# Will this change to a Trainium2 kernel pass its check?

The kernel runs 3 model parts in a row (t5enc, olmod, granited) on the 8 cores of one Trainium2 chip. It is written with Tile and Bass and kept as a source tree under src/, which a build step joins into one file. The check builds it, runs it in the instruction-level simulator with the race detector on, and compares the outputs with a reference. The source before the change passes.

## The change

~~~diff
--- a/src/common/exchange.py
+++ b/src/common/exchange.py
@@ -41,14 +41,14 @@
     def scatter(self, key, dst, src, pattern):
         self.send(key, dst, src, pattern, how="rearrange")
         self.arrive(key, [dst])
-    def to_rank0(self, key, place, src, pieces=1, last=True, acquire=()):
+    def to_rank0(self, key, place, src, acquire=()):
         sem = self._sem(key)
         for rank, target, masks in per_core(self.tc, ENG.Pool):
             self.cc.remote_dma(
                 place(rank), src, remote_sem=sem, pid=target.pnc, routing_id=target.rid, dma_engine_mask=masks[rank]
             )
-            if rank == 0 and last:
-                self.cc.wait_inc(sem, pieces * sum(m.bit_count() for m in masks), acquire=list(acquire))
+            if rank == 0:
+                self.cc.wait_inc(sem, sum(m.bit_count() for m in masks), acquire=list(acquire))
     def forget_own_send(self, key, inst):
         for trigger in self.sent[key]:
             forget(
--- a/src/common/memory.py
+++ b/src/common/memory.py
@@ -20,7 +20,7 @@
     "t5enc last attention": (4, 5, 6, 7, 3),
     "t5enc ffn": (0, 1, 2, 3, 4, 5, 6, 7),
     "olmod transposes": (5, 6, 7),
-    "olmod": (3, 4, 0, 1, 2),
+    "olmod": (0, 3, 4, 1, 2),
     "granited keys": (5, 6, 7, 4),
     "granited": (0, 1, 2, 3),
 }
--- a/src/granited/config.py
+++ b/src/granited/config.py
@@ -10,7 +10,7 @@
 KTW = 264
 LANES = {0: 8}
 PIECE = 512
-O_BEHIND = (4, 0, 0)
+O_BEHIND = (7, 0, 0)
 HOLDS = {24: 1, 42: 2, 49: 3, 55: 4, 68: 5, 77: 6, 87: 7, 96: 8, 108: 9}
 SPEC = {
     "g_m": (None, EVERY),
--- a/src/olmod/config.py
+++ b/src/olmod/config.py
@@ -22,7 +22,7 @@
 NT = 4
 NR = NG // NT
 NEG = -(2.0**100)
-AHEAD = 6
+AHEAD = 4
 WARM_A, WARM_B, WARM_Z, WARM_X = 28, 27, 12, 3
 EARLY, SHORT, LANES, PIECE = 4, 512, 5, 2 * KIB
 SPEC = {
--- a/src/schedule.py
+++ b/src/schedule.py
@@ -20,10 +20,10 @@
 """
 FEED_FORWARD = """
     F01 X2 F02 F03 X3 O4 O5 X4 F04 X5 olmod.allocate olmod.load_qkv G1 olmod.rows G2
-    olmod.load_keys:2 D0 G3 olmod.load_keys:4 D1 I0 olmod.x W0 G4 olmod.load_keys:5 I1 W1 G5
-    olmod.load_keys:7 olmod.load_values:9 olmod.masks olmod.tables D2 olmod.turn_x D3 W2
-    olmod.queries D4 W3 olmod.squares olmod.rotate olmod.new_values D5 W4 olmod.no_keys
-    olmod.load_keys:12 olmod.load_values:12 olmod.load_output W5
+    olmod.load_keys:2 D0 G3 olmod.load_keys:4 D1 I0 olmod.x W0 G4 olmod.load_keys:5 olmod.turn_x
+    I1 W1 olmod.queries G5 olmod.squares olmod.load_keys:7 olmod.load_values:9 olmod.masks
+    olmod.tables D2 D3 W2 W3 olmod.rotate D4 olmod.new_values D5 olmod.no_keys
+    olmod.load_keys:12 olmod.load_values:12 olmod.load_output W4 W5
 """
 OLMOD = """
     keys load_gate_up values load_down granited.allocate granited.vectors
--- a/src/t5enc/down.py
+++ b/src/t5enc/down.py
@@ -1,48 +1,49 @@
 from src.common.base import ENG, P
 from src.common.routes import on_rank0
 from src.t5enc.config import DC, N_HID, NF, NT
-from src.t5enc.plan import hid_view, out_view
-def down(L, i, lo, hi):
+from src.t5enc.plan import hid_view, out_pair, out_view
+def down(L, i):
     nc = L.nc
     bank, hid = L.ring.bank(), hid_view(L, i)
-    for m in range(lo // P, hi // P):
+    for m in range(DC // P):
         nc.tensor.matmul(
             bank[:, m * P : (m + 1) * P],
             L.xyraw[:, m, i * P : (i + 1) * P],
             L.const.ident[:],
-            start=(m == lo // P),
+            start=(m == 0),
             stop=False,
             skip_group_check=True,
         )
     for k in range(8 * NF):
         r, j = divmod(k, NF)
         mm = nc.tensor.matmul(
-            bank[:, lo:hi],
+            bank[:, 0:DC],
             hid[:, r, j * P : (j + 1) * P],
-            L.w_d[:, k, lo:hi],
+            L.w_d[:, k, :],
             start=False,
             stop=(k == 8 * NF - 1),
             skip_group_check=True,
         )
         L.ex.forget_own_send(("hid", i), mm)
-    if i == NT - 1 and hi == DC:
-        nc.vector.tensor_copy(L.outp[i % 2][:, lo:hi], bank[:, lo:hi])
+    src = L.outp[i // 2 % 2][:, i % 2, :]
+    if i == NT - 1:
+        nc.vector.tensor_copy(src, bank[:, 0:DC])
     else:
-        nc.scalar.copy(L.outp[i % 2][:, lo:hi], bank[:, lo:hi])
-def pieces(i):
-    return [(0, DC)] if i < NT - 1 else [(0, P), (P, DC)]
-def send_out(L, i, lo, hi):
-    src, dst = L.outp[i % 2][:, lo:hi], out_view(L, i)
+        nc.scalar.copy(src, bank[:, 0:DC])
+def send_out(L, i):
     if i < NT - N_HID:
-        L.ex.send(("out", i), dst[:, :, lo:hi], src)
-    else:
-        L.ex.to_rank0(
-            ("out", i), lambda r: dst[:, r, lo:hi], src, pieces=len(pieces(i)), last=(hi == DC), acquire=[dst]
-        )
+        L.ex.send(("out", i), out_view(L, i), L.outp[0][:, i, :])
+    elif i % 2:
+        dst = out_pair(L, i - 1)
+        src = L.outp[i // 2 % 2][:].rearrange("p n c -> p (n c)")
+        L.ex.to_rank0(("out", i), lambda r: dst[:, r, :], src, acquire=[dst])
 def arrive_out(L, i):
     L.ex.arrive(("out", i), [out_view(L, i)], hold=True)
 def store_out(L, i):
     rows = L.out[i * P : (i + 1) * P, :].rearrange("p (r c) -> p r c", r=8)
-    engine, queue = (ENG.SP, L.nc.sync) if i < NT - N_HID else (ENG.Pool, L.nc.gpsimd)
-    on_rank0(L.tc, engine, lambda: queue.dma_start(out=rows, in_=out_view(L, i)))
+    if i < NT - N_HID:
+        on_rank0(L.tc, ENG.SP, lambda: L.nc.sync.dma_start(out=rows, in_=out_view(L, i)))
+    else:
+        pair = out_pair(L, i - i % 2).rearrange("p r (n c) -> p n r c", n=2)
+        on_rank0(L.tc, ENG.Pool, lambda: L.nc.gpsimd.dma_start(out=rows, in_=pair[:, i % 2]))
 
--- a/src/t5enc/plan.py
+++ b/src/t5enc/plan.py
@@ -55,7 +55,7 @@
     L.gl = [z(f"gl{n}", [P]) for n in range(3)]
     L.rb2 = [z(f"rb2_{n}", [P], F32) for n in range(2)]
     L.hid = [z(f"hid{n}", [NF * P]) for n in range(3)]
-    L.outp = [z(f"outp{n}", [DC]) for n in range(2)]
+    L.outp = [z(f"outp{n}", [2, DC]) for n in range(2)]
     L.sst = [z(f"sst{n}", [8 * 32]) for n in range(2)]
     L.ssq2, L.rstd2, L.split2 = z("ssq2", [8 * NT], F32), z("rstd2", [NT], F32), z("split2", [2 * NT])
     L.ssq = [sums(f"ssq_in{n}", [8 * 32 * len(group)]) for n, group in enumerate(SSQ_GROUPS)]
@@ -66,7 +66,8 @@
     L.ring = a.banks("t5enc attention")
 def block(L):
     free = [L.land[:, 0 : XT_O // 2], L.scratch[:, SCRATCH // 2 - 16 :]]
-    return Block([*free, *(t[:] for t in (*L.xy, *L.ssq))], 4 * NT + len(SSQ_GROUPS) + 1)
+    outs = NT - N_HID + N_HID // 2
+    return Block([*free, *(t[:] for t in (*L.xy, *L.ssq))], 3 * NT + outs + len(SSQ_GROUPS) + 1)
 def next_landing(L, n):
     return cut(L.ssq[0], 0, [n], F32)[0:N_CORES]
 def mix_view(L, i):
@@ -77,6 +78,8 @@
     return cut(L.land, HID_O[i % N_HID], [8, NF * P])
 def out_view(L, i):
     return cut(L.scratch, OUT_O + 4 * KIB * i, [8, DC])
+def out_pair(L, i):
+    return cut(L.scratch, OUT_O + 4 * KIB * i, [8, 2 * DC])
 def out_rows(L, n):
     return out_view(L, 0)[0:n].rearrange("b r c -> b (r c)")
 def ssq_group(i):
--- a/src/t5enc/steps.py
+++ b/src/t5enc/steps.py
@@ -105,9 +105,8 @@
         if i + 1 < NT:
             stats.ffn_row_on_pool(L, i + 1)
     def project(i):
-        for cols in down.pieces(i):
-            down.down(L, i, *cols)
-            down.send_out(L, i, *cols)
+        down.down(L, i)
+        down.send_out(L, i)
     return {
         "F": lambda ij: up(*divmod(ij, 10)),
         "G": unit,
~~~

## Review

The diff widens outp in src/t5enc/plan.py and adds out_pair over the scratch tile, so the memory of both tiles decides a first hazard. Where are scratch, outp and the out views placed?

~~~text
$ cat -n src/t5enc/plan.py | sed -n '1,80p'
1	from src.common.arena import cut
2	from src.common.base import F32, KIB, N_CORES, P
3	from src.common.exchange import Block
4	from src.t5enc.config import (
5	    DC, DH, FC, HEADS, KT_D, N_HID, N_PB, N_PT, N_SN, N_XY, NF, NT, SSQ_GROUPS, STRIP, T, D,
6	)
7	WK_O, XT_O, WQ_O, WV_O = 0, 8 * KIB, 32 * KIB, 40 * KIB
8	MIX_O = 0
9	HID_O = (24 * KIB, 34 * KIB, 0, 10 * KIB)
10	XYRAW_O = 44 * KIB
11	LAND = 48 * KIB
12	SN_O = 0
13	PB_O = SN_O + N_SN * T * 4
14	PT_O = PB_O + N_PB * T * 2
15	OUT_O = 0
16	JUNK_O = PT_O
17	SCRATCH = PT_O + N_PT * T * 2
18	def allocate(L):
19	    a = L.arena
20	    e, f = a.zone("e"), a.zone("f")
21	    L.land, L.scratch = e("land", [LAND // 2]), f("scratch", [SCRATCH // 2])
22	    L.w_qkv = [cut(L.land, o, [KT_D, DC]) for o in (WQ_O, WK_O, WV_O)]
23	    L.xt, L.xyraw = cut(L.land, XT_O, [KT_D, T]), cut(L.land, XYRAW_O, [2, T])
24	    L.junk = cut(L.scratch, JUNK_O, [D])
25	    x, xy = a.zone("b"), a.zone("b")
26	    L.x = [x(f"x{i}", [D]) for i in range(NT)]
27	    L.xy = [xy(f"xy{i}", [16 * P]) for i in range(NT)]
28	    weights, down = a.zone("d"), a.zone("c")
29	    L.w_g, L.w_u = weights("w_g", [KT_D, FC]), weights("w_u", [KT_D, FC])
30	    L.w_d = down("w_d", [8 * NF, DC])
31	    attention(L, a.zone("a"))
32	    strips, ffn = a.zone("g"), a.zone("g")
33	    L.bias = [strips(f"bias{h}", [STRIP]) for h in range(HEADS)]
34	    feed_forward(L, ffn, a.zone("h"))
35	def attention(L, z):
36	    L.w_o = z("w_o", [KT_D, DC])
37	    L.qt, L.kt = z("qt", [2, T]), z("kt", [2, T])
38	    L.rb = z("rb", [T], F32)
39	    L.xs, L.xres = z("xs", [NT, DC]), z("xres", [2, T])
40	    L.mixq = [z(f"mixq{n}", [DC]) for n in range(2)]
41	    L.mixt = [z(f"mixt{n}", [2 * P]) for n in range(2)]
42	    L.xyp = [z(f"xyp{n}", [2 * P]) for n in range(N_XY)]
43	    L.sq = [z(f"sq{n}", [2 * P]) for n in range(N_XY)]
44	    L.ssqcol = [z(f"ssqcol{n}", [32]) for n in range(2)]
45	    L.ssqrow = [z(f"ssqrow{n}", [32 * len(group)]) for n, group in enumerate(SSQ_GROUPS)]
46	    L.v = z("v", [NT, HEADS, DH + 1])
47	    L.flip = z("flip", [P])
48	    L.g_a, L.g_af, L.g_m = z("g_a", [KT_D]), z("g_af", [KT_D], F32), z("g_m", [2])
49	    L.ssx, L.rstd, L.split = z("ssx", [NT], F32), z("rstd", [NT], F32), z("split", [2 * NT])
50	    L.nmax = z("nmax", [2 * 2 * NT], F32)
51	    L.rinv = z("rinv", [NT, HEADS], F32)
52	    L.mhalf = z("mhalf", [1], F32)
53	def feed_forward(L, z, sums):
54	    L.gu = [z(f"gu{n}", [2 * P]) for n in range(3)]
55	    L.gl = [z(f"gl{n}", [P]) for n in range(3)]
56	    L.rb2 = [z(f"rb2_{n}", [P], F32) for n in range(2)]
57	    L.hid = [z(f"hid{n}", [NF * P]) for n in range(3)]
58	    L.outp = [z(f"outp{n}", [DC]) for n in range(2)]
59	    L.sst = [z(f"sst{n}", [8 * 32]) for n in range(2)]
60	    L.ssq2, L.rstd2, L.split2 = z("ssq2", [8 * NT], F32), z("rstd2", [NT], F32), z("split2", [2 * NT])
61	    L.ssq = [sums(f"ssq_in{n}", [8 * 32 * len(group)]) for n, group in enumerate(SSQ_GROUPS)]
62	    L.colf, L.rowf = sums("colf", [32], F32), sums("rowf", [32], F32)
63	def attention_banks(L):
64	    a = L.arena
65	    L.pt_bank, (L.o_bank,), L.s = a.fixed("t5enc exps"), a.fixed("t5enc products"), a.fixed("t5enc scores", 1024)
66	    L.ring = a.banks("t5enc attention")
67	def block(L):
68	    free = [L.land[:, 0 : XT_O // 2], L.scratch[:, SCRATCH // 2 - 16 :]]
69	    return Block([*free, *(t[:] for t in (*L.xy, *L.ssq))], 4 * NT + len(SSQ_GROUPS) + 1)
70	def next_landing(L, n):
71	    return cut(L.ssq[0], 0, [n], F32)[0:N_CORES]
72	def mix_view(L, i):
73	    return cut(L.land, MIX_O + 4 * KIB * i, [8, 2 * P])
74	def xy_view(L, i):
75	    return L.xy[i][:].rearrange("p (r c) -> p r c", r=8)
76	def hid_view(L, i):
77	    return cut(L.land, HID_O[i % N_HID], [8, NF * P])
78	def out_view(L, i):
79	    return cut(L.scratch, OUT_O + 4 * KIB * i, [8, DC])
80	def out_rows(L, n):
~~~

The lines showed outp allocated from the zone passed as ffn, zone g, ahead of sst, and out views cut from scratch in zone f. The bank tuple of olmod changed in src/common/memory.py. Where do the zones begin and end, and what limits zone g?

~~~text
$ cat -n src/common/memory.py | sed -n '1,75p'
1	ALIGN = 256
2	ZONES = (
3	    ("shared", 2560),
4	    ("a", 35584),
5	    ("b", 24576),
6	    ("c", 20480),
7	    ("d", 40960),
8	    ("e", 49152),
9	    ("f", 24576),
10	    ("g", 11264),
11	    ("h", 3328),
12	)
13	BANK = 2048
14	BANKS = {
15	    "t5enc start": (3, 4, 5, 6, 7, 0, 1, 2),
16	    "t5enc exps": (0, 1),
17	    "t5enc products": (2,),
18	    "t5enc attention": (3,),
19	    "t5enc scores": (4, 6),
20	    "t5enc last attention": (4, 5, 6, 7, 3),
21	    "t5enc ffn": (0, 1, 2, 3, 4, 5, 6, 7),
22	    "olmod transposes": (5, 6, 7),
23	    "olmod": (3, 4, 0, 1, 2),
24	    "granited keys": (5, 6, 7, 4),
25	    "granited": (0, 1, 2, 3),
26	}
~~~

The lines gave zone g 11264 bytes and the bank tuple of olmod, which the diff reorders. How does the arena place tiles in zones, guard the limit, and take the first bank for a stage?

~~~text
$ cat -n src/common/arena.py | sed -n '1,80p'
1	from concourse import bass
2	from src.common.base import BF16, F32, P, bytes_of
3	from src.common.memory import ALIGN, BANK, BANKS, ZONES
4	class Arena:
5	    def __init__(self, sbuf, psum):
6	        self.sbuf, self.psum = sbuf, psum
7	        self.zones, at = {}, 0
8	        for name, size in ZONES:
9	            assert size % ALIGN == 0 or name == ZONES[-1][0], name
10	            self.zones[name] = (at, at + size)
11	            at += size
12	    def tile(self, name, shape, dtype, at):
13	        align = None if at % ALIGN else ALIGN
14	        return self.sbuf.tile(shape, dtype, name=name, offset=at, align_bytes=align)
15	    def zone(self, name, skip=0):
16	        lo, hi = self.zones[name]
17	        return Zone(self, lo + skip, hi)
18	    def bank(self, name, shape, dtype, n):
19	        return self.psum.tile(shape, dtype, name=name, offset=BANK * n)
20	    def banks(self, stage):
21	        return Ring(self.bank, BANKS[stage])
22	    def fixed(self, stage, columns=BANK // 4):
23	        return [self.bank(f"bank{n}", [P, columns], F32, n) for n in BANKS[stage]]
24	class Zone:
25	    def __init__(self, arena, lo, hi):
26	        self.arena, self.next, self.hi = arena, lo, hi
27	    def take(self, size):
28	        at = self.next
29	        self.next += -(-size // 32) * 32
30	        assert self.next <= self.hi, f"{self.next - self.hi} bytes too many"
31	        return at
32	    def __call__(self, name, shape, dtype=BF16, parts=P):
33	        return self.arena.tile(name, [parts, *shape], dtype, self.take(bytes_of(shape, dtype)))
34	    def slots(self, size, n):
35	        return [self.take(size) for _ in range(n)]
36	    def ring(self, shape, dtype=BF16, n=2):
37	        return Ring(self.arena.tile, self.slots(bytes_of(shape, dtype), n))
38	class Ring:
39	    def __init__(self, make, places):
40	        self.make, self.places, self.turn = make, list(places), 0
41	    def tile(self, shape, dtype, name):
42	        place = self.places[self.turn % len(self.places)]
43	        self.turn += 1
44	        return self.make(name, shape, dtype, place)
45	    def bank(self, name="bank"):
46	        return self.tile([P, BANK // 4], F32, name)
47	def cut(tile, offset, shape, dtype=BF16):
48	    flat = tile[:, offset // 2 : (offset + bytes_of(shape, dtype)) // 2]
49	    if dtype != BF16:
50	        flat = flat.bitcast(dtype)
51	    names = "abcd"[: len(shape)]
52	    if len(shape) == 1:
53	        return flat
54	    return flat.rearrange(f"p ({' '.join(names)}) -> p {' '.join(names)}", **dict(zip(names[1:], shape[1:])))
55	def backwards(ap):
56	    *outer, (step, n) = ap.ap
57	    return bass.AP(ap.tensor, ap.offset + (n - 1) * step, [*outer, [-step, n]])
~~~

The same memory lines name the zones and bank groups but no user of them. Which files place tiles in a zone or open a bank group?

~~~text
$ grep -rnE '\.zone\(|zone|\.banks\(|\.fixed\(|AHEAD|O_BEHIND|out_view|out_rows' src
src/olmod/config.py:25:AHEAD = 6
src/olmod/plan.py:15:    first, b, c, d, e = (a.zone(z) for z in "abcde")
src/olmod/plan.py:19:    assert c.next == d.next, "zone d follows c"
src/olmod/plan.py:24:    ring, spare = e.slots(KT, 4), a.zone("g")
src/olmod/plan.py:28:    masks(L, a.zone("h", 512))
src/olmod/plan.py:29:    late_tiles(L, a.zone("f"))
src/olmod/plan.py:30:    L.tp, L.ps = a.banks("olmod transposes"), a.banks("olmod")
src/olmod/steps.py:5:from src.olmod.config import AHEAD, DC, EPS, FH, NG, NT, WARM_A, WARM_B, WARM_X, WARM_Z
src/olmod/steps.py:17:        if g == AHEAD - 1:
src/schedule.py:43:        "olmod": olmod.steps(ol) | {"x": lambda: keep_rows(kit.nc, plan.out_rows(t5, OLMOD_ROWS), ol.xn[:])},
src/schedule.py:53:        t5.ring = arena.banks("t5enc last attention")
src/schedule.py:55:        t5.ring = arena.banks("t5enc ffn")
src/common/kit.py:9:        self.const = Constants(tc.nc, arena.zone("shared"))
src/common/arena.py:7:        self.zones, at = {}, 0
src/common/arena.py:10:            self.zones[name] = (at, at + size)
src/common/arena.py:15:    def zone(self, name, skip=0):
src/common/arena.py:16:        lo, hi = self.zones[name]
src/common/constants.py:4:    def __init__(self, nc, zone):
src/common/constants.py:6:        self.zeros = zone("zeros", [512])
src/common/constants.py:7:        self.ident, self.ident_f = zone("ident", [P]), zone("ident_f", [P], F32)
src/common/constants.py:8:        self.ones, self.ones_f = zone("ones", [P]), zone("ones_f", [P], F32)
src/granited/config.py:13:O_BEHIND = (4, 0, 0)
src/granited/plan.py:8:    a, b, c, d, e, f, g, h = (L.arena.zone(z) for z in "abcdefgh")
src/granited/plan.py:18:    L.pk, L.ps = L.arena.banks("granited keys"), L.arena.banks("granited")
src/granited/loads.py:6:from src.granited.config import HOLDS, LANES, LAYERS, O_BEHIND, OWN, PIECE
src/granited/loads.py:29:        if n == O_BEHIND[l]:
src/t5enc/down.py:4:from src.t5enc.plan import hid_view, out_view
src/t5enc/down.py:35:    src, dst = L.outp[i % 2][:, lo:hi], out_view(L, i)
src/t5enc/down.py:43:    L.ex.arrive(("out", i), [out_view(L, i)], hold=True)
src/t5enc/down.py:47:    on_rank0(L.tc, engine, lambda: queue.dma_start(out=rows, in_=out_view(L, i)))
src/t5enc/stats.py:14:def rows_of(L, col, out_rows):
src/t5enc/stats.py:18:            out_rows[:, 32 * q : 32 * q + 32], L.rowf[32 * q : 32 * q + 1, :], channels=P
src/t5enc/plan.py:20:    e, f = a.zone("e"), a.zone("f")
src/t5enc/plan.py:25:    x, xy = a.zone("b"), a.zone("b")
src/t5enc/plan.py:28:    weights, down = a.zone("d"), a.zone("c")
src/t5enc/plan.py:31:    attention(L, a.zone("a"))
src/t5enc/plan.py:32:    strips, ffn = a.zone("g"), a.zone("g")
src/t5enc/plan.py:34:    feed_forward(L, ffn, a.zone("h"))
src/t5enc/plan.py:65:    L.pt_bank, (L.o_bank,), L.s = a.fixed("t5enc exps"), a.fixed("t5enc products"), a.fixed("t5enc scores", 1024)
src/t5enc/plan.py:66:    L.ring = a.banks("t5enc attention")
(44 lines in all)
~~~

The arena showed a bump cursor in steps of 32 bytes with an assert at the zone end and no release; several zone cursors can overlay. The grep showed src/olmod/plan.py line 24 placing spare in zone g. Which olmod tiles share bytes with t5enc tiles in zones a and g?

~~~text
$ cat -n src/olmod/plan.py | sed -n '1,80p'
1	from src.common.arena import Ring
2	from src.common.base import BF16, F32, KIB, N_CORES, bytes_of
3	from src.common.exchange import Block
4	from src.common.memory import ALIGN
5	from src.olmod.config import (
6	    B, D, DC, FH, FL, GP, HC, HD, HL, NG, NJ, NJ1, NL, NR, NT, PAIRS, SG,
7	)
8	from src.olmod.rows import ROW
9	W = 8 * KIB
10	GROUP = 4 * KIB
11	KT = NJ * 128 * 2
12	def allocate(L):
13	    a = L.arena
14	    L.v_dram = L.nc.dram_tensor("v_new_rows", [B, NL], BF16)
15	    first, b, c, d, e = (a.zone(z) for z in "abcde")
16	    L.at_w = first.slots(W, 3)
17	    early_rows(L, first)
18	    keys, tail = b.slots(GROUP, 6), c.slots(GROUP, 5)
19	    assert c.next == d.next, "zone d follows c"
20	    L.at_keys = [*keys, d.take(GROUP), *tail]
21	    L.at_values = [*d.slots(GROUP, 9), *e.slots(GROUP, 3)]
22	    L.at_gate_up = [*keys[::2], *L.at_w[1:], tail[0], tail[2], tail[4]]
23	    landings(L, e)
24	    ring, spare = e.slots(KT, 4), a.zone("g")
25	    L.kt_ring = Ring(a.tile, [*ring, *spare.slots(KT, 2)])
26	    L.kt_new, L.r_qk = e("kt_new", [NG, GP, SG]), e("r_qk", [2, B], F32)
27	    L.v_new = spare("v_new", [NG, HD])
28	    masks(L, a.zone("h", 512))
29	    late_tiles(L, a.zone("f"))
30	    L.tp, L.ps = a.banks("olmod transposes"), a.banks("olmod")
31	def early_rows(L, z):
32	    L.xn = z("xn", [D], parts=B)
33	    L.row_b, L.row_g = z("row_b", [6, 128], parts=1), z("row_g", [2, NL], parts=1)
34	    L.rot = z("rot", [128], F32)
35	    L.xt = z("xt", [DC, B])
36	    L.sq = z("sq", [2 * HL, B])
37	    L.ss_mine = z("ss_mine", [2 * B], F32, parts=1)
38	    L.at_vn, L.at_qt = z.next, z.next + 2 * NL
39	    L.qkg, L.qk_rot = z("qkg", [2 * HL, B], F32), z("qk_rot", [2 * HL, B], F32)
40	def aligned(L, z, name, shape, dtype):
41	    return L.arena.tile(name, shape, dtype, z.take(-(-bytes_of(shape[1:], dtype) // ALIGN) * ALIGN))
42	def landings(L, z):
43	    tile = lambda name, width, dtype: aligned(L, z, name, [B, N_CORES, width], dtype)
44	    L.a_all, L.b_all = tile("a_all", NL, BF16), tile("b_all", ROW, F32)
45	    L.z_all, L.d_all = tile("z_all", NL, BF16), tile("d_all", ROW, F32)
46	    every = (L.a_all, L.b_all, L.z_all, L.d_all)
47	    L.block = Block([t[:] for t in every], len(every))
48	def masks(L, z):
49	    L.mask_a = z("mask_a", [NT, GP])
50	    L.qm = z("qm", [NR, NT, 32])
51	    L.mask_b = z("mask_b", [5, GP, SG])
52	    L.perm_f, L.perm = z("perm_f", [NR, NT, GP], F32), z("perm", [NR, NT, GP])
53	    L.cols = z("cols", [6], F32)
54	    L.eps = z("eps", [1], F32)
55	def late_tiles(L, z):
56	    sent = lambda name, width, dtype: aligned(L, z, name, [B, width], dtype)
57	    L.a_mine, L.b_mine = sent("a_mine", NL, BF16), sent("b_mine", ROW, F32)
58	    L.z_mine, L.d_mine = sent("z_mine", D, BF16), sent("d_mine", ROW, F32)
59	    L.mx, L.shift, L.sums = z("mx", [5], F32), z("shift", [1], F32), z("sums", [5], F32)
60	    L.e, L.et = z("e", [NJ1 * 128]), z("et", [NJ1, PAIRS])
61	    L.den, L.rden = z("den", [1], F32), z("rden", [PAIRS], F32)
62	    L.mixt = z("mixt", [HL, B])
63	    L.mt_all, L.x1t = z("mt_all", [DC, B]), z("x1t", [DC, B])
64	    L.gains = z("gains", [2, NL], parts=B)
65	    L.ss_a, L.r_a, L.diag = z("ss_a", [1], F32, B), z("r_a", [1], F32, B), z("diag", [B], parts=B)
66	    L.junk = [z(f"junk{n}", [128], parts=B) for n in range(2)]
67	    L.hid = [z(f"hid{k}", [HC], parts=B) for k in range(2)]
68	    L.hidt = [z(f"hidt{k}", [FH, B]) for k in range(2)]
69	    L.ss_m = z("ss_m", [1], F32, B)
70	def results(L):
71	    tile, at = L.arena.tile, L.at_values
72	    L.x1n = tile("x1n", [B, N_CORES, NL], F32, at[9])
73	    L.res = tile("res", [B, D], BF16, at[11])
74	    L.sg = tile("sg", [B, 2, FL // 2], F32, at[8])
~~~

The grep placed AHEAD in src/olmod/steps.py line 17, beside the group loop. What do turn_x, queries, squares and rotate call, and what does AHEAD trigger?

~~~text
$ cat -n src/olmod/steps.py | sed -n '1,75p'
1	from src.common.base import BF16
2	from src.common.constants import LN_EXP, SILU, preload
3	from src.common.matmul import idle
4	from src.olmod import attn, consts, down, loads, mlp, plan, qkv, residual
5	from src.olmod.config import AHEAD, DC, EPS, FH, NG, NT, WARM_A, WARM_B, WARM_X, WARM_Z
6	def warm(L, n, behind=None):
7	    idle(L.nc, L.tp.bank("ps_warm"), L.const.zeros, n, behind)
8	def tables(L):
9	    L.nc.vector.memset(L.eps[:], EPS)
10	    preload(L.nc, LN_EXP)
11	def cached_keys(L):
12	    L.kt = {}
13	    for g in range(NG):
14	        attn.keys_transpose(L, g)
15	        if g == 2:
16	            attn.open_scores(L)
17	        if g == AHEAD - 1:
18	            qkv.finish_qk(L)
19	            attn.scores(L, 0)
20	        if g == 2 * NT:
21	            attn.scores(L, 1)
22	    attn.scores(L, 2)
23	def cached_values(L):
24	    attn.softmax(L)
25	    attn.transpose_weights(L)
26	    for g in range(NG):
27	        attn.weighted_values(L, g)
28	        if g == 3:
29	            attn.denominators(L)
30	def mix(L):
31	    attn.mix_to_rows(L)
32	    consts.gains(L)
33	    warm(L, WARM_A)
34	def output(L):
35	    residual.output_projection(L)
36	    residual.residual_on_pe(L)
37	def first_residual(L):
38	    warm(L, WARM_B)
39	    warm(L, WARM_X, L.b_all[:].bitcast(BF16)[:, 0, :8])
40	    residual.first_residual(L)
41	def hidden(L):
42	    preload(L.nc, SILU)
43	    residual.first_residual_rows(L)
44	    mlp.gate_up(L, 0, range(DC))
45	    mlp.silu_product(L, 0)
46	    mlp.gate_up(L, 1, range(DC // 2))
47	    mlp.transpose_hidden(L, 0)
48	    mlp.gate_up(L, 1, range(DC // 2, DC))
49	    mlp.silu_product(L, 1)
50	    preload(L.nc, LN_EXP)
51	    down.down(L, range(3))
52	    mlp.transpose_hidden(L, 1)
53	    down.down(L, range(3, FH))
54	def rotate(L):
55	    consts.rotation_matrix(L)
56	    qkv.rotate_qk(L)
57	def settle(L):
58	    L.ex.settle(L.ss_mine, L.a_mine, L.b_mine, L.z_mine)
59	    warm(L, WARM_Z)
60	def steps(L):
61	    return {
62	        "rows": lambda: loads.rows(L),
63	        "load_qkv": lambda: loads.qkv(L),
64	        "load_keys": lambda n: loads.keys(L, n),
65	        "load_values": lambda n: loads.values(L, n),
66	        "load_output": lambda: loads.output(L),
67	        "load_gate_up": lambda: loads.gate_up(L),
68	        "load_down": lambda: loads.down(L),
69	        "allocate": lambda: plan.allocate(L),
70	        "tables": lambda: tables(L),
71	        "masks": lambda: consts.masks(L),
72	        "turn_x": lambda: qkv.transpose_x(L),
73	        "queries": lambda: qkv.project_qk(L),
74	        "squares": lambda: qkv.send_squares(L),
75	        "rotate": lambda: rotate(L),
~~~

The grep showed src/schedule.py switching t5.ring at lines 53 and 55 and wiring olmod.x at line 43. What is the complete order of steps, and which of them lie between D, W, I and the moved olmod steps?

~~~text
$ cat -n src/schedule.py | sed -n '1,75p'
1	from src.common.handover import keep_rows
2	from src.common.order import see_all
3	from src.common.script import Runner
4	from src.granited import steps as granited
5	from src.granited.config import B as GRANITED_ROWS
6	from src.olmod import steps as olmod
7	from src.olmod.config import B as OLMOD_ROWS
8	from src.t5enc import plan
9	from src.t5enc import steps as t5enc
10	START = """
11	    B6 T0 U0 B1 T1 U1 B1 K0 T2 R0 K1 E0 R1 U2 E1 T3 K2 R2 E2 U3 T4 K3 R3 U4 E3 T5 K4 R4 K5 E4 U5
12	    R5 E5 Q0 V0
13	"""
14	ATTENTION = """
15	    S0 Q2 S1 Q1 P0 V5 S2 V1 P1 V4 S3 V3 P2 S4 V2 P3 S5 A0 Q3 A1 N0 P4 M0 A2 P5 S6 Q4 S7 A3 N1
16	    Q5 P6 M1 S8 A4 Y0 P7 A5 S9 N2 O0 P8 A6 X0 S10 H1 A7 M2 N3 P9 S11 O1
17	"""
18	LAST_ATTENTION = """
19	    A8 M3 A9 N4 P10 Y3 P11 X1 M4 A10 A11 F00 N5 O2 O3 M5
20	"""
21	FEED_FORWARD = """
22	    F01 X2 F02 F03 X3 O4 O5 X4 F04 X5 olmod.allocate olmod.load_qkv G1 olmod.rows G2
23	    olmod.load_keys:2 D0 G3 olmod.load_keys:4 D1 I0 olmod.x W0 G4 olmod.load_keys:5 I1 W1 G5
24	    olmod.load_keys:7 olmod.load_values:9 olmod.masks olmod.tables D2 olmod.turn_x D3 W2
25	    olmod.queries D4 W3 olmod.squares olmod.rotate olmod.new_values D5 W4 olmod.no_keys
26	    olmod.load_keys:12 olmod.load_values:12 olmod.load_output W5
27	"""
28	OLMOD = """
29	    keys load_gate_up values load_down granited.allocate granited.vectors
30	    granited.load_early mix granited.constants output granited.rope residual hidden down settle sum
31	    result
32	"""
33	GRANITED = """
34	    x load:0 tables first_x keys:0,0,1,2 project:0 attend:0 out:0
35	    load:1 mlp:0 tables keys:1,0 down:0 next:1 keys:1,1,2,3 project:1 attend:1 out:1
36	    load:2 mlp:1 tables keys:2,0 down:1 next:2 keys:2,1,2,3 project:2 attend:2 out:2
37	    mlp:2 down:2
38	"""
39	def program(kit, t5, ol, gr):
40	    ex, arena = kit.ex, kit.arena
41	    run = Runner({
42	        "t5enc": t5enc.steps(t5),
43	        "olmod": olmod.steps(ol) | {"x": lambda: keep_rows(kit.nc, plan.out_rows(t5, OLMOD_ROWS), ol.xn[:])},
44	        "granited": granited.steps(gr) | {"x": lambda: granited.take_x(gr, ol.res[0:GRANITED_ROWS, :])},
45	    })
46	    t5enc.open_layer(t5)
47	    ol.ss_all = plan.next_landing(t5, 2 * OLMOD_ROWS)
48	    run("t5enc", START)
49	    t5enc.late_constants(t5)
50	    with ex.block(plan.block(t5)):
51	        plan.attention_banks(t5)
52	        run("t5enc", ATTENTION)
53	        t5.ring = arena.banks("t5enc last attention")
54	        run("t5enc", LAST_ATTENTION)
55	        t5.ring = arena.banks("t5enc ffn")
56	        run("t5enc", FEED_FORWARD)
57	    with ex.block(ol.block):
58	        run("olmod", OLMOD)
59	    with ex.block(gr.block):
60	        run("granited", GRANITED)
61	        see_all(kit.tc, kit.nc.sync, kit.stream.log, ex.log)
62	        run("granited", "finish")
~~~

The diff changes to_rank0 in src/common/exchange.py and the argument of Block. How are semaphores keyed, counted and waited for there?

~~~text
$ cat -n src/common/exchange.py | sed -n '1,80p'
1	from contextlib import contextmanager
2	from typing import NamedTuple
3	from concourse import mybir
4	from src.common.base import ENG, GROUPS
5	from src.common.order import forget
6	from src.common.routes import per_core
7	SLOTS = "R p f -> S p R f"
8	ONE_ROW = "R p f -> S (R p) f"
9	SLICES = "R p (S f) -> S p R f"
10	class Block(NamedTuple):
11	    landings: list
12	    exchanges: int
13	class Exchange:
14	    def __init__(self, tc):
15	        self.tc, self.nc, self.cc = tc, tc.nc, None
16	        self.log = []
17	    @contextmanager
18	    def block(self, b):
19	        with self.tc.collective(replica_groups=GROUPS, shared_outs=b.landings, sems=b.exchanges) as self.cc:
20	            self.sem, self.owed, self.sent = {}, {}, {}
21	            yield self
22	            assert len(self.sem) == b.exchanges
23	        self.cc = None
24	    def _sem(self, key):
25	        if key not in self.sem:
26	            self.sem[key] = self.cc.sems[len(self.sem)]
27	        return self.sem[key]
28	    def send(self, key, dst, src, pattern=SLOTS, how="repeat"):
29	        inc = self.cc.remote_dma_broadcast_einops(dst, src, remote_sem=self._sem(key), **{how: pattern})
30	        self.owed[key] = self.owed.get(key, 0) + inc
31	        self.sent.setdefault(key, []).append(self.cc.last_trigger)
32	        self.log.append(self.cc.last_trigger.ins.name)
33	    def arrive(self, key, aps, hold=False):
34	        mark = self.cc.wait_inc(self.sem[key], self.owed[key], acquire=aps, block_collective=hold)
35	        self.log.append(mark.ins.name)
36	        return mark
37	    def gather(self, key, dst, src, pattern=SLOTS):
38	        self.send(key, dst, src, pattern)
39	        self.arrive(key, [dst])
40	        return dst
41	    def scatter(self, key, dst, src, pattern):
42	        self.send(key, dst, src, pattern, how="rearrange")
43	        self.arrive(key, [dst])
44	    def to_rank0(self, key, place, src, pieces=1, last=True, acquire=()):
45	        sem = self._sem(key)
46	        for rank, target, masks in per_core(self.tc, ENG.Pool):
47	            self.cc.remote_dma(
48	                place(rank), src, remote_sem=sem, pid=target.pnc, routing_id=target.rid, dma_engine_mask=masks[rank]
49	            )
50	            if rank == 0 and last:
51	                self.cc.wait_inc(sem, pieces * sum(m.bit_count() for m in masks), acquire=list(acquire))
52	    def forget_own_send(self, key, inst):
53	        for trigger in self.sent[key]:
54	            forget(
55	                self.tc, inst, trigger, "the arrivals cover this core's own block",
56	                query=mybir.DependencyQuery.ANY_SYNC,
57	            )
58	    def settle(self, *sources):
59	        for t in sources:
60	            self.nc.gpsimd.memset(t[0:1, 0:1], 0.0)
~~~

Answers: olmod/plan.py puts two kt_ring slots and v_new in zone g over gu, hid and outp, and xt, sq, qkg in zone a; squares land on ssq_in0 (schedule.py 47); to_rank0 waits once. Hazards: v_new or ring against outp; xt against late t5enc tiles in zone a; ss_all on ssq_in0; Pool waits; bank order; exchange count. Which constants fix these offsets?

~~~text
$ grep -rnE '^ *([A-Z][A-Z0-9]*(_[A-Z]+)?)(, [A-Z][A-Z0-9_]*)* = [^{"]*$' src/olmod/config.py
2:B = 48
3:D = 2048
4:DC = D // 128
5:HL, HD = 2, 128
6:S = 256
7:NL = HL * HD
8:FL = 1024
9:FB = FL // 128
10:FH, HC = FB // 2, FL // 2
11:GU = 2
12:PAIRED = [slice(at + f, at + 256, 2) for at in (0, 256) for f in range(2)]
13:HIDDEN = (PAIRED, [*PAIRED[:2], slice(256, 384), slice(384, 512)])
14:PAIRS = B * HL
15:GP = 8
16:NG = PAIRS // GP
17:SG = 128 // GP
18:NJ = S // SG
19:NJ1 = NJ + 1
20:EPS = 1e-06
21:SCALE = 0.088388348
22:NT = 4
23:NR = NG // NT
24:NEG = -(2.0**100)
25:AHEAD = 6
26:WARM_A, WARM_B, WARM_Z, WARM_X = 28, 27, 12, 3
27:EARLY, SHORT, LANES, PIECE = 4, 512, 5, 2 * KIB
~~~

Answer: KT is 4096 bytes and v_new lies at 8192 to 11264 of zone g; xt, sq and qkg lie late in zone a, before qk_rot. Those lines fix the olmod side. Plan.py lines 36 to 52 put small t5enc tiles late in zone a. Which t5enc constants set their offsets, and which t5enc lines still use them, sst or ssq?

~~~text
$ grep -rnE '^(N_|NT|NF|HEADS|DH|SSQ_G|KT_D|T,|T =|D,|D =|DC)[A-Za-z0-9_, ]*=|L\.(mhalf|g_m|v|flip|split|ssqcol|ssqrow|rstd|sst|split2|sq|xyp|ssq)\b' src/t5enc
src/t5enc/stats.py:7:    by_pow(L.nc, rstd, ssq, RMS_EPS, D, L.mhalf[:, 0:1])
src/t5enc/stats.py:21:    L.nc.vector.transpose(L.sst[i % 2][:].rearrange("p (r c) -> p r c", r=8), ssq_view(L, i))
src/t5enc/stats.py:23:    part, n = L.sst[i % 2][:].rearrange("p (r c) -> p c r", r=8)[:, 0, :], 8
src/t5enc/stats.py:30:        rstd_of(L, part, L.rstd2[:, i : i + 1], L.split2[:, 2 * i : 2 * i + 2])
src/t5enc/stats.py:34:    row_broadcast(L, L.split2[:, 2 * i : 2 * i + 2], L.rb2[i % 2][:])
src/t5enc/config.py:2:T, D, FF = 768, 2048, 5120
src/t5enc/config.py:3:NT = T // P
src/t5enc/config.py:4:HEADS, DH = 4, 64
src/t5enc/config.py:5:DC = D // N_CORES
src/t5enc/config.py:7:KT_D = D // P
src/t5enc/config.py:9:NF = FC // P
src/t5enc/config.py:13:N_SN, N_PB, N_PT = 2, 4, 8
src/t5enc/config.py:14:N_XY = 3
src/t5enc/config.py:15:N_HID = 4
src/t5enc/config.py:16:SSQ_GROUPS = ((0,), (1,), (2, 3), (4, 5))
src/t5enc/attn.py:41:            [(p, L.v[:, b, h, :]) for b, p in enumerate(blocks(pt, NT))],
src/t5enc/attn.py:51:    transposed(L.nc, L.mixt[i % 2][:], every(L.mixq[i % 2], 2), L.flip[:], (blocks(view, 2), view))
src/t5enc/plan.py:42:    L.xyp = [z(f"xyp{n}", [2 * P]) for n in range(N_XY)]
src/t5enc/plan.py:43:    L.sq = [z(f"sq{n}", [2 * P]) for n in range(N_XY)]
src/t5enc/plan.py:44:    L.ssqcol = [z(f"ssqcol{n}", [32]) for n in range(2)]
src/t5enc/plan.py:45:    L.ssqrow = [z(f"ssqrow{n}", [32 * len(group)]) for n, group in enumerate(SSQ_GROUPS)]
src/t5enc/plan.py:46:    L.v = z("v", [NT, HEADS, DH + 1])
src/t5enc/plan.py:47:    L.flip = z("flip", [P])
src/t5enc/plan.py:48:    L.g_a, L.g_af, L.g_m = z("g_a", [KT_D]), z("g_af", [KT_D], F32), z("g_m", [2])
src/t5enc/plan.py:49:    L.ssx, L.rstd, L.split = z("ssx", [NT], F32), z("rstd", [NT], F32), z("split", [2 * NT])
src/t5enc/plan.py:52:    L.mhalf = z("mhalf", [1], F32)
src/t5enc/plan.py:59:    L.sst = [z(f"sst{n}", [8 * 32]) for n in range(2)]
src/t5enc/plan.py:60:    L.ssq2, L.rstd2, L.split2 = z("ssq2", [8 * NT], F32), z("rstd2", [NT], F32), z("split2", [2 * NT])
src/t5enc/plan.py:61:    L.ssq = [sums(f"ssq_in{n}", [8 * 32 * len(group)]) for n, group in enumerate(SSQ_GROUPS)]
src/t5enc/plan.py:69:    return Block([*free, *(t[:] for t in (*L.xy, *L.ssq))], 4 * NT + len(SSQ_GROUPS) + 1)
src/t5enc/plan.py:71:    return cut(L.ssq[0], 0, [n], F32)[0:N_CORES]
src/t5enc/plan.py:86:    view = L.ssq[n][:].rearrange("p (r k c) -> p r k c", r=8, c=32)
src/t5enc/steps.py:17:    nc.gpsimd.memset(L.mhalf[:], -0.5)
src/t5enc/steps.py:19:    for col in (*L.ssqcol, L.colf):
src/t5enc/steps.py:21:    nc.vector.memset(L.v[:, :, :, DH : DH + 1], 1.0)
src/t5enc/steps.py:25:    for ssq in L.ssq:
src/t5enc/steps.py:27:    reversal(L.nc, L.flip[:])
src/t5enc/steps.py:45:        "R": lambda i: stats.row_broadcast(L, L.split[:, 2 * i : 2 * i + 2], L.rb[:, span(i, 1)]),
src/t5enc/ffn.py:40:        mul[3] = [L.ssq[ssq_group(i + 1)], L.sst[(i + 1) % 2]]
src/t5enc/loads.py:25:        s.run("t5_bias", [*strips, Load(L.g_m, ins["g_m"][:].rearrange("(m p) -> p m", p=P))])
(50 lines in all)
~~~

Answer: N_XY is 3, so t5enc mhalf lies at 32992 to 33024 of zone a, inside xt at 31744 to 33280. outp1 now spans 8192 to 9216 of zone g, sharing v_new's first 1024 bytes. Turn_x now precedes G5. Which t5enc step computes row 5 statistics with mhalf, and what do G, I, D and W issue?

~~~text
$ cat -n src/t5enc/steps.py | sed -n '48,127p'
48	        "Q": lambda i: qkv.project_qk(L, 0, i)(),
49	        "V": lambda b: qkv.project_v(L, b)(),
50	    }
51	def attention_steps(L):
52	    def unit(u):
53	        attn.scores(L, u)
54	        attn.softmax(L, u)
55	    def transposes(u):
56	        attn.transpose_p(L, u, 0)
57	        attn.transpose_p(L, u, 1)
58	    def arrive_mix(i, hold=False):
59	        L.ex.arrive(("mix", i), [plan.mix_view(L, i)], hold)
60	    def mix(i):
61	        attn.transpose_mix(L, i)
62	        L.ex.send(("mix", i), plan.mix_view(L, i), L.mixt[i % 2][:])
63	        if i != 1:
64	            arrive_mix(i)
65	    return {
66	        "S": unit,
67	        "P": transposes,
68	        "A": lambda u: attn.attend(L, u),
69	        "N": lambda i: attn.normalize(L, i),
70	        "M": mix,
71	        "H": lambda i: arrive_mix(i, hold=True),
72	        "Y": lambda i: wo.residual_t(L, i),
73	        "V": lambda b: qkv.project_v(L, b)(),
74	        "Q": lambda i: qkv.project_qk(L, 0, i)(),
75	        "O": lambda i: wo.project_o(L, i),
76	        "X": lambda i: wo.send_xy(L, i),
77	    }
78	def feed_forward_steps(L):
79	    later = [lambda: None]
80	    def up(i, j):
81	        if j == 0:
82	            stats.ffn_columns(L, 0)
83	            stats.ffn_stats(L, 0)
84	        activate, gate = ffn.ffn_up(L, i, j)
85	        if j == 0:
86	            stats.ffn_row(L, 0)
87	        later.pop()()
88	        activate()
89	        later.append(gate)
90	        if j == 2:
91	            stats.ffn_columns(L, 1)
92	            stats.ffn_stats(L, 1)
93	        if j == NF - 1:
94	            later.pop()()
95	            ffn.send_hid(L, i)
96	    def unit(i):
97	        if i == 1:
98	            stats.ffn_row(L, i)
99	        ffn.ffn_unit(L, i)
100	        if i + 1 < NT:
101	            stats.ffn_stats(L, i + 1)
102	        if i == 2:
103	            L.ex.arrive(("xy", NT - 1), [L.xy[NT - 1][:]], hold=True)
104	        ffn.send_hid(L, i)
105	        if i + 1 < NT:
106	            stats.ffn_row_on_pool(L, i + 1)
107	    def project(i):
108	        for cols in down.pieces(i):
109	            down.down(L, i, *cols)
110	            down.send_out(L, i, *cols)
111	    return {
112	        "F": lambda ij: up(*divmod(ij, 10)),
113	        "G": unit,
114	        "D": project,
115	        "I": lambda i: down.arrive_out(L, i),
116	        "W": lambda i: down.store_out(L, i),
117	    }
118	def steps(L):
119	    return start_steps(L) | attention_steps(L) | feed_forward_steps(L)
~~~

Answer: ffn_stats of row 5 runs inside G4 (lines 100 to 101), before turn_x; D sends and W stores. A sharper hazard remains: queries now precedes G5 while squares follows it, and both olmod and t5enc ffn rings use bank 0. Does project_qk release its bank itself, or leave it open until send_squares?

~~~text
$ cat -n src/olmod/qkv.py | sed -n '1,80p'
1	from src.common.base import BF16, F32, N_CORES
2	from src.common.evacuate import times, transposed
3	from src.common.exchange import ONE_ROW
4	from src.common.layout import blocks, every
5	from src.common.matmul import accumulate, side_by_side
6	from src.common.norms import by_exp, row_sums, squares
7	from src.olmod.config import B, D, DC, GP, HD, HL, NG, NL, NR, NT, SG
8	def transpose_x(L):
9	    ps = L.tp.tile([128, 1024], BF16, "tp")
10	    bank = blocks(ps, DC, B), ps[:, : DC * B]
11	    transposed(L.nc, L.xt[:].rearrange("p c b -> p (c b)"), every(L.xn, DC), L.const.ident[:B, :B], bank)
12	def weight(L, n):
13	    return L.wqkv[n][:].rearrange("p (c n) -> p c n", c=DC)
14	def project_qk(L):
15	    L.ps_qk = L.ps.tile([128, 2 * HL, B], F32, "ps_qk")
16	    for t in range(2):
17	        w = weight(L, t)
18	        for h in range(HL):
19	            pairs = [(w[:, c, h * HD : (h + 1) * HD], L.xt[:, c, :]) for c in range(DC)]
20	            accumulate(L.nc, L.ps_qk[:, HL * t + h, :], pairs)
21	    squares(L.nc, L.sq[:], L.ps_qk[:])
22	def send_squares(L):
23	    ps_ss = L.ps.tile([1, 2, B], F32, "ps_ss")
24	    row_sums(L.nc, ps_ss[:], L.const.ones[:, 0:1], [L.sq[:, h::HL, :] for h in range(HL)])
25	    L.nc.vector.tensor_copy(L.ss_mine[:], ps_ss[:].rearrange("o t b -> o (t b)"))
26	    L.ex.gather("ss", L.ss_all, L.ss_mine[:], ONE_ROW)
27	def rotate_qk(L):
28	    times(L.nc, L.qkg[:], L.ps_qk[:], L.gqk.unsqueeze(2).to_broadcast([128, 2 * HL, B]))
29	    ps = L.tp.tile([128, 2 * HL, B], F32, "ps_rot")
30	    L.nc.tensor.matmul(ps[:], L.rot[:], L.qkg[:], start=True, stop=True)
31	    L.nc.scalar.copy(L.qk_rot[:], ps[:])
32	def project_v(L):
33	    nc, wv = L.nc, weight(L, 2)
34	    L.vn = L.arena.tile("vn", [B, NL], BF16, L.at_vn)
35	    ps_v = L.tp.tile([128, NL], F32, "ps_v")
36	    halves = [(slice(64 * n, 64 * n + B), slice(HD * n, HD * (n + 1))) for n in range(HL)]
37	    side_by_side(
38	        nc, [ps_v[rows, cols] for rows, cols in halves], lambda c, n: (L.xt[:, c, :], wv[:, c, halves[n][1]]), range(DC)
39	    )
40	    for rows, cols in halves:
41	        nc.scalar.copy(L.vn[:, cols], ps_v[rows, cols])
42	    nc.gpsimd.dma_start(out=L.v_dram[:, :], in_=L.vn[:])
43	    src = L.v_dram.rearrange("b n -> (b n)").rearrange("(g i e) -> i g e", g=NG, i=GP)
44	    nc.gpsimd.dma_start(out=L.v_new[0:128:SG, :, :], in_=src)
45	def finish_qk(L):
46	    nc, r = L.nc, L.r_qk
47	    L.qt = L.arena.tile("qt", [HD, B, HL], BF16, L.at_qt)
48	    ps_t = L.tp.tile([128, 2, B], F32, "ps_t")
49	    row_sums(nc, ps_t[:].rearrange("p t b -> p (t b)"), L.const.ones_f[:N_CORES, :], [L.ss_all])
50	    by_exp(nc, r[:], ps_t[:], L.eps[:], D)
51	    per_head = [r[:, t, :].unsqueeze(2).to_broadcast([128, B, HL]) for t in range(2)]
52	    times(nc, L.qt[:], L.qk_rot[:, 0:HL, :].rearrange("p h b -> p b h"), per_head[0])
53	    q = L.qt[:].rearrange("p b h -> p (b h)").rearrange("p (s t i) -> p s t i", s=NR, t=NT)
54	    for s in range(NR):
55	        nc.vector.tensor_copy(L.qm[:, s, :, GP * s : GP * (s + 1)], q[:, s])
56	    new = L.kt_new[:].rearrange("p g i s -> p (g i) s")[:, :, 0].rearrange("p (b h) -> p b h", h=HL)
57	    times(nc, new, L.qk_rot[:, HL : 2 * HL, :].rearrange("p h b -> p b h"), per_head[1])
~~~

Answer: ps_qk stays open from project_qk to rotate_qk, so bank 0 is held over G5, D2 and D3. project_v writes v_new in rows 0 to 128 by step SG and holds no memset, so the other rows are likely zeroed by an earlier step that was not read. Does the changed kernel stop on outp1 against v_new?

## Verdict

1. The change widens outp, sends tiles 2 to 5 in pairs, moves olmod steps, reorders olmod banks, and lowers AHEAD.
2. Exchanges: out uses 2 + 2 keys, matching Block; to_rank0 waits once per pair key. Closed.
3. xt (31744 to 33280 of zone a) covers mhalf (32992), but row 5 statistics run in G4, before turn_x. Closed. Squares land on ssq_in0, which holds group (0,); olmod.x follows I0 and precedes W0 (schedule.py 23). Closed.
4. ps_qk holds bank 0 from queries to rotate (qkv.py 15, 28), across G5, D2, D3. The number of ffn ring draws was not read; the placement of D4 after rotate makes it likely sound. Open.
5. AHEAD 4 still transposes groups 0 to 3 before scores 0. O_BEHIND 7 was not read. Open.
6. Weighs most: zone g. Before, outp ended at 1536 + 768 + 1024 + 3840 + 1024 = 8192, where v_new begins (two KT slots of 4096). Now outp1 lies at 8192 to 9216, inside v_new. D2 and D3 write it. project_v (after D4) fills rows by step SG only, so a zeroing stands earlier, likely in olmod.masks, ahead of D2. D2's first write of outp1 would then wait for the release of v_new: a cycle. The zeroing line itself was not read, so this is the likely outcome, not a closed one.

Forecast: deadlock.

## The check

~~~text
tile_stack_t5enc_olmod_granited.py: 50 modules, 2200 lines
E   concourse.bass_interp.DeadlockException: Deadlock detected!
E   Tile k_past7_5005 (needed by I-8288, InstRemoteWaitInc from src/common/stream.py:26) is waiting for a slot of tag 'offset=62720 bytes=4096 bufs=1 align_bytes=256' of pool 'sbuf' (bufs=1); live tiles on the bytes of that tag's free slots: w_d_123.
E   Tile outp1_173 (needed by I-3533, InstTensorCopy from src/t5enc/down.py:32) is waiting for a slot of tag 'offset=206080 bytes=1024 bufs=1 align_bytes=256' of pool 'sbuf' (bufs=1); live tiles on the bytes of that tag's free slots: v_new_1962.
E   Tile ps_col_4286 (needed by I-4287, InstMatmult from src/common/matmul.py:24) is waiting for a slot of tag 'offset=12288 bytes=2048 bufs=1 align_bytes=32' of pool 'psum' (bufs=1); all of that tag's slots are held by bank_3490.
E   If the tiles on a line above must be live at the same time, raise bufs= for their tag or give some of them another tag.
E   If tiles on the same bytes must be live at the same time, give one of them other bytes, for example with offset= or a larger ring window.
Core 0 deadlocked waiting for tile slot k_past7_5005 (space=SB, bytes=524288, tag=Some("offset=62720 bytes=4096 bufs=1 align_bytes=256_sbuf_95")) in I-8288
Core 0 deadlocked waiting for tile slot outp1_173 (space=SB, bytes=131072, tag=Some("offset=206080 bytes=1024 bufs=1 align_bytes=256_sbuf_95")) in I-3533
Core 0 deadlocked waiting for tile slot ps_col_4286 (space=PSUM, bytes=262144, tag=Some("offset=12288 bytes=2048 bufs=1 align_bytes=32_psum_98")) in I-4287
(cores stuck: [0]; every core's waits and its program are in check.log)
1 failed
~~~

## Finding the cause

The check stopped in the scheduler: outp1_173, needed by down.py line 32, waits for bytes at 206080 that v_new_1962 holds. This follows the overlap of outp1 with v_new. Which lines of the tree write v_new?

~~~text
$ grep -rnE 'v_new|L\.(outp|sst|ssq2|rstd2|split2|gu|gl|rb2|hid|bias)\b' src
src/olmod/mlp.py:16:    gated(L.nc, L.hid[half][:], ps[:B, :], ps[64 : 64 + B, :], ACTF.Silu, L.sg[:, half, :])
src/olmod/mlp.py:20:    transposed(L.nc, L.hidt[half][:], [L.hid[half][:, cols] for cols in HIDDEN[half]], L.const.ident[:B, :B], bank, 1 - half)
src/olmod/attn.py:48:    v = [*blocks(L.vc[g], NJ, HD), L.v_new[:, g, :]]
src/olmod/consts.py:23:    for t in (L.qm, L.v_new):
src/olmod/plan.py:14:    L.v_dram = L.nc.dram_tensor("v_new_rows", [B, NL], BF16)
src/olmod/plan.py:27:    L.v_new = spare("v_new", [NG, HD])
src/olmod/plan.py:67:    L.hid = [z(f"hid{k}", [HC], parts=B) for k in range(2)]
src/olmod/qkv.py:44:    nc.gpsimd.dma_start(out=L.v_new[0:128:SG, :, :], in_=src)
src/granited/mlp.py:24:    nc.vector.scalar_tensor_tensor(L.hid[:], L.ga[:], rr, gu[:, 128:256], op0=ALU.mult, op1=ALU.mult)
src/granited/mlp.py:26:    nc.vector.transpose(ht[:], L.hid[:].rearrange("p (f t) -> p t f", t=4))
src/granited/plan.py:67:    L.th, L.ga, L.hid = z("th", [P], F32), z("ga", [P], F32), z("hid", [P])
src/t5enc/down.py:28:    src = L.outp[i // 2 % 2][:, i % 2, :]
src/t5enc/down.py:35:        L.ex.send(("out", i), out_view(L, i), L.outp[0][:, i, :])
src/t5enc/down.py:38:        src = L.outp[i // 2 % 2][:].rearrange("p n c -> p (n c)")
src/t5enc/stats.py:21:    L.nc.vector.transpose(L.sst[i % 2][:].rearrange("p (r c) -> p r c", r=8), ssq_view(L, i))
src/t5enc/stats.py:23:    part, n = L.sst[i % 2][:].rearrange("p (r c) -> p c r", r=8)[:, 0, :], 8
src/t5enc/stats.py:26:        total = L.ssq2[:, 8 * i + n : 8 * i + 2 * n]
src/t5enc/stats.py:30:        rstd_of(L, part, L.rstd2[:, i : i + 1], L.split2[:, 2 * i : 2 * i + 2])
src/t5enc/stats.py:34:    row_broadcast(L, L.split2[:, 2 * i : 2 * i + 2], L.rb2[i % 2][:])
src/t5enc/stats.py:36:    rows_of(L, L.colf, L.rb2[i % 2])
src/t5enc/attn.py:27:        biased_minus(L.nc, sn, L.s[hh][:, 0:T], L.bias[h][:, c0 : c0 + T], nmax)
src/t5enc/plan.py:33:    L.bias = [strips(f"bias{h}", [STRIP]) for h in range(HEADS)]
src/t5enc/plan.py:54:    L.gu = [z(f"gu{n}", [2 * P]) for n in range(3)]
src/t5enc/plan.py:55:    L.gl = [z(f"gl{n}", [P]) for n in range(3)]
src/t5enc/plan.py:56:    L.rb2 = [z(f"rb2_{n}", [P], F32) for n in range(2)]
src/t5enc/plan.py:57:    L.hid = [z(f"hid{n}", [NF * P]) for n in range(3)]
src/t5enc/plan.py:58:    L.outp = [z(f"outp{n}", [2, DC]) for n in range(2)]
src/t5enc/plan.py:59:    L.sst = [z(f"sst{n}", [8 * 32]) for n in range(2)]
src/t5enc/plan.py:60:    L.ssq2, L.rstd2, L.split2 = z("ssq2", [8 * NT], F32), z("rstd2", [NT], F32), z("split2", [2 * NT])
src/t5enc/ffn.py:23:    return times(L.nc, L.hid[i % 3][:, j * P : (j + 1) * P], g[:], gu[:, P : 2 * P])
src/t5enc/ffn.py:28:    gu, g = L.gu[n % 3], L.gl[n % 3]
src/t5enc/ffn.py:30:        scale(L, gu, bank, L.rb2[i % 2])
src/t5enc/ffn.py:36:    rb2, c = L.rb2[i % 2], L.ffn_counters
src/t5enc/ffn.py:38:    mul = {NF: [*L.gu, *L.gl, L.hid[i % 3]]}
src/t5enc/ffn.py:40:        mul[3] = [L.ssq[ssq_group(i + 1)], L.sst[(i + 1) % 2]]
src/t5enc/ffn.py:46:                gu = L.gu[j % 3]
src/t5enc/ffn.py:52:                c.step(gelu(L, L.gl[j % 3], gu), "act")
src/t5enc/ffn.py:58:                c.step(multiply(L, i, n, L.gl[n % 3], L.gu[n % 3]), "mul")
src/t5enc/ffn.py:61:    L.ex.send(key, view, L.hid[i % 3][:])
src/t5enc/loads.py:23:    strips = [Load(L.bias[h], bass.AP(ins["pos_bias"], h * NB, [[1, P], [1, STRIP]])) for h in range(HEADS)]
~~~

The grep pointed to consts.py line 23, a loop over qm and v_new, as an earlier touch of v_new besides qkv.py line 44. Does masks zero the whole v_new tile there, and on which engine?

~~~text
$ cat -n src/olmod/consts.py | sed -n '1,60p'
1	from src.common.base import ALU, F32
2	from src.common.matmul import columns_of
3	from src.common.rope import rotation, signed_sines
4	from src.olmod.config import B, GP, NEG, NL, NR, NT, SG
5	def gains(L):
6	    ps = L.ps.tile([B, 2, NL], F32, "ps_gain")
7	    L.nc.tensor.matmul(
8	        ps[:].rearrange("b k n -> b (k n)"), L.const.ones[0:1, :B], L.row_g[:].rearrange("o k n -> o (k n)"),
9	        start=True, stop=True,
10	    )
11	    L.nc.vector.tensor_copy(L.gains[:], ps[:])
12	def rotation_matrix(L):
13	    signed_sines(L.nc, L.row_b[:, 1, :], 64)
14	    ps = L.tp.tile([128, 6], F32, "ps_col")
15	    columns_of(L.nc, ps, [L.row_b[:, k, :] for k in range(6)], L.const.ones)
16	    L.nc.vector.tensor_copy(L.cols[:], ps[:])
17	    L.gqk = L.cols[:, 2:6]
18	    rotation(L.nc, L.rot, L.const.ident_f[:], L.cols[:, 0:1], L.cols[:, 1:2], 64)
19	def no_keys(L):
20	    L.nc.gpsimd.memset(L.kt_new[:], 0.0)
21	def masks(L):
22	    pool = L.nc.gpsimd
23	    for t in (L.qm, L.v_new):
24	        pool.memset(t[:], 0.0)
25	    pool.memset(L.mask_a[:], NEG)
26	    pool.affine_select(
27	        out=L.mask_a[:], in_=L.mask_a[:], compare_op=ALU.not_equal, fill=0.0, base=0,
28	        pattern=[[0, NT], [-1, GP]], channel_multiplier=1,
29	    )
30	    pool.affine_select(
31	        out=L.mask_a[:], in_=L.mask_a[:], compare_op=ALU.is_ge, fill=0.0, base=GP,
32	        pattern=[[0, NT], [0, GP]], channel_multiplier=-1,
33	    )
34	    pool.memset(L.mask_b[:], 1.0)
35	    pool.affine_select(
36	        out=L.mask_b[:], in_=L.mask_b[:], compare_op=ALU.is_equal, fill=0.0, base=0,
37	        pattern=[[0, 5], [-1, GP], [0, SG]], channel_multiplier=1,
38	    )
39	    pool.affine_select(
40	        out=L.mask_b[:, 4], in_=L.mask_b[:, 4], compare_op=ALU.is_ge, fill=1.0, base=SG * GP,
41	        pattern=[[0, GP], [-1, SG]], channel_multiplier=-SG,
42	    )
43	    by_row = L.const.ident_f[:].rearrange("p (t s i) -> p s t i", t=NT, s=4)[:, :NR]
44	    pool.tensor_copy(L.perm_f[:], by_row)
45	    pool.tensor_copy(L.perm[:], by_row)
~~~

Olmod plan.py lines 24 to 27 take two ring slots and then v_new from zone g, so taking v_new first would move it over gu, gl and rb2. Do ffn.py's lines end all use of those three tiles within unit G5?

~~~text
$ cat -n src/t5enc/ffn.py | sed -n '1,62p'
1	from src.common.base import ACTF, P
2	from src.common.evacuate import times
3	from src.common.matmul import accumulate
4	from src.t5enc.config import KT_D, NF, NT
5	from src.t5enc.plan import hid_view, ssq_group, xy_view
6	from src.t5enc.stats import ffn_columns
7	def gate_and_up(L, i, j, bank):
8	    xy = xy_view(L, i)
9	    for half, w in ((0, L.w_g), (1, L.w_u)):
10	        pairs = [(w[:, k, j * P : (j + 1) * P], xy[:, k // 2, k % 2 * P : (k % 2 + 1) * P]) for k in range(KT_D)]
11	        last = accumulate(L.nc, bank[:, half * P : (half + 1) * P], pairs)
12	    return last
13	def scale(L, gu, bank, rb2):
14	    return times(
15	        L.nc,
16	        gu[:].rearrange("p (h t) -> p h t", h=2),
17	        bank[:, 0 : 2 * P].rearrange("p (h t) -> p h t", h=2),
18	        rb2[:].unsqueeze(1).broadcast_to([P, 2, P]),
19	    )
20	def gelu(L, g, gu):
21	    return L.nc.scalar.activation(out=g[:], in_=gu[:, 0:P], func=ACTF.Gelu_apprx_tanh)
22	def multiply(L, i, j, g, gu):
23	    return times(L.nc, L.hid[i % 3][:, j * P : (j + 1) * P], g[:], gu[:, P : 2 * P])
24	def ffn_up(L, i, j):
25	    bank = L.ring.bank()
26	    gate_and_up(L, i, j, bank)
27	    n = NF * i + j
28	    gu, g = L.gu[n % 3], L.gl[n % 3]
29	    def activate():
30	        scale(L, gu, bank, L.rb2[i % 2])
31	        gelu(L, g, gu)
32	    return activate, lambda: multiply(L, i, j, g, gu)
33	def ffn_unit(L, i):
34	    nc = L.nc
35	    banks = [L.ring.bank() for _ in range(NF)]
36	    rb2, c = L.rb2[i % 2], L.ffn_counters
37	    pe, dve = {NF: [L.w_g, L.w_u, L.xy[i]]}, {NF: [*banks, rb2]}
38	    mul = {NF: [*L.gu, *L.gl, L.hid[i % 3]]}
39	    if i + 1 < NT:
40	        mul[3] = [L.ssq[ssq_group(i + 1)], L.sst[(i + 1) % 2]]
41	    with c.section(pe=pe, dve=dve, act={NF: []}, mul=mul):
42	        for j, bank in enumerate(banks):
43	            c.step(gate_and_up(L, i, j, bank), "pe")
44	        for j in range(NF + 1):
45	            if j < NF:
46	                gu = L.gu[j % 3]
47	                if j >= 3:
48	                    c.wait(nc.vector, "mul", j - 2)
49	                c.wait(nc.vector, "pe", j + 1)
50	                c.step(scale(L, gu, banks[j], rb2), "dve")
51	                c.wait(nc.scalar, "dve", j + 1)
52	                c.step(gelu(L, L.gl[j % 3], gu), "act")
53	            if j == 3 and i + 1 < NT:
54	                ffn_columns(L, i + 1)
55	            if j > 0:
56	                c.wait(nc.vector, "act", j)
57	                n = j - 1
58	                c.step(multiply(L, i, n, L.gl[n % 3], L.gu[n % 3]), "mul")
59	def send_hid(L, i):
60	    key, view = ("hid", i), hid_view(L, i)
61	    L.ex.send(key, view, L.hid[i % 3][:])
62	    L.nc.gpsimd.nop()
~~~

The arena grep showed granited/plan.py line 8 opening zone g as well. Which granited tiles lie in zone g, so that a moved v_new or moved ring slots would meet them?

~~~text
$ cat -n src/granited/plan.py | sed -n '1,75p'
1	from src.common.arena import Ring
2	from src.common.base import BF16, F32, KIB, P
3	from src.common.exchange import Block
4	from src.granited.config import B, D, E, KTW, LAYERS, OWN
5	SLOT = 4 * KIB
6	KT = 16 * KTW * 2
7	def allocate(L):
8	    a, b, c, d, e, f, g, h = (L.arena.zone(z) for z in "abcdefgh")
9	    slots(L, a, b, c, d, e)
10	    last = a.take(D * 2)
11	    L.kv_ring.places.append(a.take(SLOT))
12	    sending(L, a)
13	    constants(L, e)
14	    L.kt_ring = Ring(L.arena.tile, [g.take(KT), f.take(KT)])
15	    landings(L, f, last)
16	    attention(L, h, f)
17	    mlp(L, g, f)
18	    L.pk, L.ps = L.arena.banks("granited keys"), L.arena.banks("granited")
19	def slots(L, a, b, c, d, e):
20	    ring = lambda *places: Ring(L.arena.tile, places)
21	    q0, q1 = a.take(2 * SLOT), e.take(2 * SLOT)
22	    gate_up = [*b.slots(SLOT, 6), *a.slots(SLOT, 2), *c.slots(SLOT, 5), d.take(SLOT)]
23	    L.d_ring, v1 = ring(*d.slots(SLOT, 8)), a.take(2 * SLOT)
24	    L.gu_ring = ring(*gate_up, d.take(SLOT), e.take(SLOT))
25	    v0, o = e.slots(2 * SLOT, 2)
26	    e.take(512)
27	    L.k_ring = ring(*e.slots(SLOT, 2))
28	    L.kv_ring = ring(e.take(SLOT))
29	    L.q_ring, L.v_ring, L.o_ring = ring(q0, q1), ring(v0, v1), ring(o)
30	def constants(L, z):
31	    L.qpad, L.ptb = z("qpad", [4, 160]), z("ptb", [4, 128])
32	    L.vnew, L.pnew, L.knew = z("vnew", [P]), z("pnew", [P]), z("knew", [B])
33	    L.rot, L.turn = z("rot", [2, P]), z("turn", [E], F32)
34	    L.angles, L.cs = z("angles", [2, P], parts=1), z("cs", [2], F32)
35	    L.gain0 = z("gain0", [16])
36	    L.gains, L.half_gains = z("gains", [2, LAYERS, 2]), z("half_gains", [2, LAYERS, 2], F32)
37	    L.hot, L.stack = z("hot", [B]), z("stack", [B])
38	    L.stack32, L.eye = z("stack32", [B], F32), z("eye", [E], F32)
39	    L.x_own = z("x_own", [OWN], parts=B)
40	    at = z.next
41	    L.xa0, L.sq0 = z("xa_0", [8, 64]), z("sq_0", [512])
42	    L.osb = L.arena.tile("osb", [B, P, 2], BF16, at)
43	    L.eps = z("eps", [1], F32)
44	def landings(L, z, last):
45	    L.got = {}
46	    for l in range(LAYERS):
47	        for kind, shape in (("xa", [8, 64]), ("mix", [8, 64]), ("xm", [8, 64]), ("hid", [8, 128])):
48	            if kind == "xa" and l == 0:
49	                continue
50	            L.got[kind, l] = z(f"{kind}{l}", shape)
51	    for kind, l in [key for key in L.got if key[0][0] == "x"]:
52	        L.got[kind + "_ss", l] = L.arena.tile(f"{kind}{l}_ss", [8, 2 * B], BF16, z.take(256))
53	    L.got["last", 0] = L.arena.tile("in_last", [B, 8, OWN], BF16, last)
54	    L.block = Block([t[:] for t in L.got.values()], len(L.got))
55	def sending(L, z):
56	    spaced = lambda: Ring(L.arena.tile, z.slots(256, 2))
57	    L.pay_ring, L.mt_ring, L.ht_ring, L.row_ring = (spaced() for _ in range(4))
58	    L.x_ring = z.ring([64], F32)
59	def attention(L, z, small):
60	    L.p, L.part = z("p", [KTW]), z("part", [P], F32, E)
61	    L.lr, L.r = z("lr", [B], F32), z("r", [B], F32)
62	    L.kvs, L.qt = z("kvs", [P]), z("qt", [64])
63	    L.diag, L.hotp = z("diag", [P]), z("hotp", [B])
64	    L.junk_ring = z.ring([B], F32)
65	    L.st, L.st2 = small("st", [8], F32), small("st2", [8], F32)
66	def mlp(L, z, small):
67	    L.th, L.ga, L.hid = z("th", [P], F32), z("ga", [P], F32), z("hid", [P])
68	    L.gx, L.sq = z("gx", [64], F32), z("sq", [64])
69	    L.lastx = small("lastx", [64])
70	    L.stm = small("stm", [8], F32)
~~~

Masks memsets all of v_new on Pool at consts.py lines 23 to 24. No gu, gl or rb2 access of ffn.py comes after unit G5. Granited's kt_ring opens zone g at its start. Does placing v_new ahead of the two spare ring slots remove the cycle?

The message names outp1_173, needed by the copy in src/t5enc/down.py line 32, waiting for bytes held by v_new_1962. In zone g, the tiles before outp take 1536 + 768 + 1024 + 3840 = 7168 bytes. With 512 bytes per tile, outp ended at 8192, exactly where v_new began after two KT slots of 4096. The new shape [2, DC] in src/t5enc/plan.py line 58 puts outp1 at 8192 to 9216. olmod.masks zeroes v_new on Pool (consts.py 23 to 24) before D2 first writes outp1, and v_new stays live until the weighted values (attn.py 48), which come after D2. So D2's copy never gets its bytes, and its PSUM bank, bank_3490, stays held against ps_col. The wait of k_past7 on w_d is likely a consequence, since later D steps read w_d.

~~~diff
--- a/src/olmod/plan.py
+++ b/src/olmod/plan.py
@@ -22,9 +22,9 @@
     L.at_gate_up = [*keys[::2], *L.at_w[1:], tail[0], tail[2], tail[4]]
     landings(L, e)
     ring, spare = e.slots(KT, 4), a.zone("g")
+    L.v_new = spare("v_new", [NG, HD])
     L.kt_ring = Ring(a.tile, [*ring, *spare.slots(KT, 2)])
     L.kt_new, L.r_qk = e("kt_new", [NG, GP, SG]), e("r_qk", [2, B], F32)
-    L.v_new = spare("v_new", [NG, HD])
     masks(L, a.zone("h", 512))
     late_tiles(L, a.zone("f"))
     L.tp, L.ps = a.banks("olmod transposes"), a.banks("olmod")
~~~

v_new then covers 0 to 3072 of zone g, over gu, gl and part of rb2, which G5 finishes with before masks. outp at 7168 to 9216 shares bytes with the second spare key slot, first needed after D5. The build likely finishes and the check likely passes.

~~~text
tile_stack_t5enc_olmod_granited.py: 50 modules, 2200 lines
Relative error of output 0 in the simulator: 4.385e-03
Relative error of output 1 in the simulator: 6.640e-03
Relative error of output 2 in the simulator: 7.488e-03
1 passed
~~~

The fix was run again with one part left out at a time (lines of the changed kernel):
- src/olmod/plan.py:25: needed; without it: E   AttributeError: 'common_kit__Layer' object has no attribute 'v_new'. Did you mean: 'kt_new'?
- src/olmod/plan.py:27: needed; without it: E   AssertionError: 3072 bytes too many

## Why

In zone g, src/t5enc/plan.py places outp after 7168 bytes of other tiles. Widening each outp tile from 512 to 1024 bytes moved outp1 to 8192 to 9216, where src/olmod/plan.py places v_new. The step olmod.masks zeroes v_new (src/olmod/consts.py, lines 23 and 24) before D2 first writes outp1, and src/olmod/attn.py line 48 still reads v_new later. Tile's scheduler stopped at the build: outp1_173, needed at src/t5enc/down.py line 32, waited for bytes held by v_new_1962. Taking v_new before the two spare key slots, with the rest of the change kept, passed the check.

In these runs, v_new shared bytes without a deadlock where the t5enc tiles beneath it had their last use before olmod.masks, and the build deadlocked where one of them, outp1, was first written after it.

Read before the verdict: src/t5enc/plan.py:1-80, src/common/memory.py:1-75, src/common/arena.py:1-80, src/olmod/plan.py:1-80, src/olmod/steps.py:1-75, src/schedule.py:1-75, src/common/exchange.py:1-80, src/t5enc/steps.py:48-127, src/olmod/qkv.py:1-80.
